# Will this change to a Trainium2 kernel pass its check?

The kernel runs 3 model parts in a row (bertl, mixerl, mpt1b) on the 8 cores of one Trainium2 chip. It is written with Tile and Bass and kept as a source tree under src/, which a build step joins into one file. The check builds it, runs it in the instruction-level simulator with the race detector on, and compares the outputs with a reference. The source before the change passes.

## The change

~~~diff
--- a/src/bertl/outproj.py
+++ b/src/bertl/outproj.py
@@ -3,6 +3,7 @@
 from src.common import norms
 from src.common.ctx import ALU
 from src.common.flip import flip_rows
+from src.common.layout import CHUNKS, Q
 from src.common.section import Section
 def _project(k, g, between):
     nc, a, s = k.nc, k.a, k.s
@@ -36,7 +37,7 @@
 def flip(k, g):
     a, s = k.a, k.s
     rows, pair = GROUPS[g][1], ROWS[g][3]
-    outs = [(slice(32 * c, 32 * c + 32), a[f"x1TA{c}"]) for c in range(3)] if g == "A" else [(slice(0, rows), a["x1TB"])]
+    outs = [(slice(Q * i, Q * j), a[f"x1TA{c}"]) for c, (i, j) in enumerate(CHUNKS)] if g == "A" else [(slice(0, rows), a["x1TB"])]
     marks = flip_rows(k, a["nrm" + g][:], rows, pair, [(part, out[:]) for part, out in outs])
     for (_, out), pieces in zip(outs, marks):
         for m in pieces:
--- a/src/bertl/plan.py
+++ b/src/bertl/plan.py
@@ -1,4 +1,5 @@
 from src.common.ctx import BF, F32
+from src.common.layout import CHUNKS
 PLAN = {
     "part": (4384, (128, 10, 2, 2), F32, 0, 1),
     "bv": (4544, (128, 128), BF, 0, 0),
@@ -40,10 +41,10 @@
 }
 for _i, _n in enumerate(("bo", "ga", "ba", "gm", "bm", "bd")):
     PLAN["r_" + _n] = (67584 + 2048 * _i, (96, 1024), BF, 0, 4 if _n in ("gm", "bm") else 2)
-for _i in range(3):
-    PLAN[f"x1TA{_i}"] = (206336 + 512 * _i, (128, 8, 32), BF, 1, 1)
-    PLAN[f"allxA{_i}"] = (88576 + 4096 * _i, (128, 8, 8, 32), BF, 0, 2)
-    PLAN[f"hidA{_i}"] = (203264 + 2048 * _i, (128, 4, 2, 128), BF, 2, 2)
+for _i, (_a, _b) in enumerate(CHUNKS):
+    PLAN[f"x1TA{_i}"] = (206336 + 256 * _a, (128, 8, 16 * (_b - _a)), BF, 1, 1)
+    PLAN[f"allxA{_i}"] = (88576 + 2048 * _a, (128, 8, 8, 16 * (_b - _a)), BF, 0, 2)
+    PLAN[f"hidA{_i}"] = (203264 + 1024 * _a, (128, 4, _b - _a, 128), BF, 2, 2)
 for _i in range(4):
     PLAN[f"p{_i}"] = (109056 + 2048 * _i, (128, 2, 512), BF, 1, 1)
 PLAN["ls"] = (117248, (128, 512), F32, 1, 1)
--- a/src/common/layout.py
+++ b/src/common/layout.py
@@ -2,6 +2,9 @@
 Q = 16
 ALL = ("core_a", "core_b", "hbm")
 GROUPS = [list(range(CORES))]
+CHUNKS = ((0, 1), (1, 2), (2, 4), (4, 6))
+def chunk(j):
+    return next((c, j - first) for c, (first, last) in enumerate(CHUNKS) if j < last)
 SHARDS = {
     "bertl_w_q": (None, ALL), "bertl_w_k": (None, ALL), "bertl_w_v": (None, ALL),
     "bertl_b_q": (ALL,), "bertl_b_k": (ALL,), "bertl_b_v": (ALL,),
--- a/src/common/mlp.py
+++ b/src/common/mlp.py
@@ -3,21 +3,32 @@
 def _pair(k):
     k.unit = (k.unit + 1) % 2
     return k.unit
-def up(k, w, x, hid, m, cols, col, wm=None):
+def _sum(k, bank, w, xs, wm, first, n):
+    kt = xs[0].shape[2]
+    for f in range(first, first + n):
+        rhs = xs[f // kt][:, :, f % kt, :]
+        mm = k.nc.tensor.matmul(bank, lhsT=w[:, f, wm * 128 : (wm + 1) * 128], rhs=rhs, start=f == 0, stop=f == kt * len(xs) - 1)
+    return mm
+def begin(k, w, xs, wm):
+    a, x, i = k.a, xs[0], _pair(k)
+    with Section(k, "up_begin") as s:
+        m = s.pe.mark(_sum(k, a.pairs[i][:, 0, : 8 * x.shape[3]], w, xs, wm, 0, x.shape[2]))
+        s.ends(m, w, x, a.pairs[i])
+    return i
+def up(k, w, x, hid, m, cols, col, wm=None, begun=None):
     nc, a = k.nc, k.a
-    i = _pair(k)
+    xs = x if isinstance(x, list) else [x]
+    i = _pair(k) if begun is None else begun
     wm = m if wm is None else wm
-    kt, n = x.shape[2], 8 * x.shape[3]
+    kt, n = xs[0].shape[2], 8 * xs[0].shape[3]
     with Section(k, "up") as s:
-        bank = a.pairs[i][:, 0, :n]
-        for f in range(kt):
-            mm = nc.tensor.matmul(bank, lhsT=w[:, f, wm * 128 : (wm + 1) * 128], rhs=x[:, :, f, :], start=f == 0, stop=f == kt - 1)
-        full = s.pe.mark(mm)
+        bank, first = a.pairs[i][:, 0, :n], 0 if begun is None else kt
+        full = s.pe.mark(_sum(k, bank, w, xs, wm, first, kt * len(xs) - first))
         s.act.wait(full)
         out = hid[:, m].rearrange("p j (r q) -> p r j q", q=16)
         b = cols[:, col + m : col + m + 1] if cols is not None else 0.0
         e = s.act.mark(nc.scalar.activation(out=out, in_=bank.rearrange("p (r j q) -> p r j q", r=8, q=16), func=ACT.Gelu_apprx_tanh, bias=b))
-        s.ends(full, w, x)
+        s.ends(full, w, *xs[begun is not None :])
         s.ends(e, a.pairs[i], hid, *([cols] if cols is not None else []))
 def down(k, w, hid, j, part):
     nc, a = k.nc, k.a
--- a/src/common/stream.py
+++ b/src/common/stream.py
@@ -49,10 +49,6 @@
     def open(self):
         self.gates += 1
         self.k.nc.tensor.nop().then_inc(self.gate_sem, 1)
-    def turn(self):
-        with self._section({}):
-            self.open()
-            self.k.nc.sync.wait_ge(self.gate_sem, self.gates)
     def later(self, src, columns, order=None):
         pieces = [iter(self._pieces(tensor, src, c0)) for tensor, c0 in columns]
         self.waiting += [next(pieces[i]) for i in order] if order else [x for p in pieces for x in p]
--- a/src/mixerl/channelnorm.py
+++ b/src/mixerl/channelnorm.py
@@ -1,6 +1,7 @@
 from src.common import norms
 from src.common.ctx import ALU
 from src.common.flip import flip_rows
+from src.common.layout import CHUNKS, Q
 from src.common.section import Section
 from src.mixerl.config import EPS
 def norm(k):
@@ -25,10 +26,10 @@
         s.ends(m, ln, a["n1"], a["x1m"])
 def flip(k):
     a = k.a
-    parts = [(slice(32 * i, 32 * i + 32), a[f"n1T{i}"][:]) for i in range(3)]
+    parts = [(slice(Q * first, Q * last), a[f"n1T{i}"][:]) for i, (first, last) in enumerate(CHUNKS)]
     with Section(k, "flip_c") as s:
         marks = flip_rows(k, a["n1"][:], 96, 3, parts)
-        for i in range(3):
+        for i in range(len(CHUNKS)):
             for m in marks[i]:
                 s.makes(m, a[f"n1T{i}"])
                 s.ends(m, a.pairs[3])
--- a/src/mixerl/plan.py
+++ b/src/mixerl/plan.py
@@ -1,4 +1,5 @@
 from src.common.ctx import BF, F32
+from src.common.layout import CHUNKS
 PLAN = {
     "wtu": (6144, (128, 6, 512), BF, 0, 3),
     "wtd": (12288, (128, 4, 768), BF, 0, 3),
@@ -16,10 +17,10 @@
     "n1": (196096, (96, 1024), BF, 3, 3),
     "y1": (204800, (96, 1024), BF, 4, 5),
 }
-for _i in range(3):
-    PLAN[f"n1T{_i}"] = (206848 + 512 * _i, (128, 8, 32), BF, 3, 4)
-    PLAN[f"alln{_i}"] = (88576 + 4096 * _i, (128, 8, 8, 32), BF, 3, 4)
-    PLAN[f"mhid{_i}"] = (109056 + 2048 * _i, (128, 4, 2, 128), BF, 4, 4)
+for _i, (_a, _b) in enumerate(CHUNKS):
+    PLAN[f"n1T{_i}"] = (206848 + 256 * _a, (128, 8, 16 * (_b - _a)), BF, 3, 4)
+    PLAN[f"alln{_i}"] = (88576 + 2048 * _a, (128, 8, 8, 16 * (_b - _a)), BF, 3, 4)
+    PLAN[f"mhid{_i}"] = (109056 + 1024 * _a, (128, 4, _b - _a, 128), BF, 4, 4)
 for _j, _at in enumerate((67584, 69632, 71680, 77824, 133632, 135680)):
     PLAN[f"mpart{_j}"] = (115200 + 2048 * _j, (128, 1024), BF, 4, 4)
     PLAN[f"mrp{_j}"] = (_at, (128, 1024), BF, 4, 4)
--- a/src/mpt1b/loads.py
+++ b/src/mpt1b/loads.py
@@ -1,5 +1,5 @@
 def up(k):
     k.stream.later(k.ins["mpt1b_w_up"], [(k.a["pwu0"], 0), (k.a["pwu1"], 512)])
 def down(k):
-    k.stream.later(k.ins["mpt1b_w_down"], [(k.a[f"pwd{i}"], 512 * i) for i in range(4)], [2, 2, 3, 0, 1, 0, 1, 0, 1, 0, 1, 2, 3, 2, 3, 3])
+    k.stream.later(k.ins["mpt1b_w_down"], [(k.a[f"pwd{i}"], 512 * i) for i in range(4)], [2, 2, 2, 2, 3, 0, 1, 0, 1, 0, 1, 0, 1, 3, 3, 3])
 
--- a/src/mpt1b/norm.py
+++ b/src/mpt1b/norm.py
@@ -18,11 +18,11 @@
                 mm = nc.tensor.matmul(bank[:, n * 64 : (n + 1) * 64], lhsT=a["pn"][:64, f : f + 128], rhs=a["ident"][:64, :64], start=True, stop=True)
             full = s.pe.mark(mm)
             src = bank.rearrange("p (f t two) -> p f t two", f=4, two=2)[:, :, :, 1]
-            dst = a["pnT"][:, 4 * half : 4 * half + 4, :]
+            dst = a[f"pnT{half}"][:]
             line = s.dve if half else s.act
             line.wait(full)
             e = line.mark(nc.vector.tensor_copy(out=dst, in_=src) if half else nc.scalar.copy(out=dst, in_=src))
-            s.makes(e, a["pnT"])
+            s.makes(e, a[f"pnT{half}"])
             s.ends(e, a.pairs[2])
         s.ends(full, a["pn"], a["ident"])
 
--- a/src/mpt1b/plan.py
+++ b/src/mpt1b/plan.py
@@ -1,16 +1,16 @@
 from src.common.ctx import BF, F32
 PLAN = {
     "odd": (6144, (128, 2, 128), BF, 4, 5),
-    "palln": (127488, (128, 8, 8, 32), BF, 4, 5),
     "fold0": (137728, (128, 512), F32, 4, 4),
     "fold1": (139776, (128, 512), F32, 4, 4),
     "phid": (96768, (128, 8, 2, 128), BF, 5, 5),
     "pn": (117248, (96, 1024), BF, 5, 5),
-    "pnT": (119296, (128, 8, 32), BF, 5, 5),
 }
 for _i, _at in enumerate((187904, 196096, 51200, 59392)):
     PLAN[f"pwd{_i}"] = (_at, (128, 8, 512), BF, 4, 5)
 for _i in range(2):
+    PLAN[f"palln{_i}"] = (127488 + 2048 * _i, (128, 8, 4, 32), BF, 4, 5)
+    PLAN[f"pnT{_i}"] = (119296 + 256 * _i, (128, 4, 32), BF, 5, 5)
     PLAN[f"pwu{_i}"] = (150016 + 16384 * _i, (128, 16, 512), BF, 2, 5)
 for _i in range(8):
     PLAN[f"prp{_i}"] = (100864 + 1024 * _i, (128, 512), BF, 5, 5)
--- a/src/schedule.py
+++ b/src/schedule.py
@@ -4,7 +4,7 @@
 from src.bertl import outproj, residual, secondnorm
 from src.bertl import plan as bertl_plan
 from src.bertl.attention import group_a, group_b
-from src.common import consts, gain, mlp, plan, rows, stream
+from src.common import consts, gain, layout, mlp, plan, rows, stream
 from src.common.arena import Arena, plan_of
 from src.common.ctx import Ctx
 from src.common.exchange import Link
@@ -58,7 +58,7 @@
     output.store(k, k.outs[i][rows, :], k.every[i][rows, :])
 def first_link(k):
     a = k.a
-    with Link(k, "attention", 5, [a[n][:] for n in ("recvA", "recvB", "allxA0", "allxA1", "allxA2")]) as link:
+    with Link(k, "attention", 6, [a[n][:] for n in ("recvA", "recvB", *(f"allxA{c}" for c in range(4)))]) as link:
         group_a(k)
         k.pid = k.nc.sync.partition_id()
         k.pid_both = k.nc.partition_id([EngineType.SP, EngineType.Activation])
@@ -66,7 +66,7 @@
         warm(k, 3, 3)
         outproj.project_a(k)
         group_b(k, lambda k: outproj.flip(k, "A"))
-        for c in range(3):
+        for c in range(4):
             link.gather(a[f"allxA{c}"][:], a[f"x1TA{c}"][:], "R p k t -> S p R k t")
         link.scatter(a["recvB"][:], a["mixB"][:], "R p S t -> S p R t")
         k.nc.scalar.preload_act_table_set("gelu_apprx_tanh_and_others")
@@ -78,23 +78,27 @@
     outs = [a[n][:] for n in ("allxB", *(f"rp{j}" for j in range(6)), "ht", "ot")]
     with Link(k, "tokens", 8, [*outs, k.every[0][0:768, :]]) as link:
         mpt1b_loads.up(k)
-        for m in range(4):
-            up(k, "wu", "allxA0", "hidA0", m, "bertl", drips=2 * (m == 3))
+        def units(c, ms, drips=0):
+            for m in ms:
+                up(k, "wu", f"allxA{c}", f"hidA{c}", m, "bertl", drips)
+        units(0, range(4))
+        units(1, range(4))
+        units(2, (0, 1), 3)
         outproj.project_b(k)
         k.stream.drip(4, opened=True)
-        for m in range(4):
-            up(k, "wu", "allxA1", "hidA1", m, "bertl", drips=1)
-        outproj.flip_b(k)
-        link.gather(a["allxB"][:], a["x1TB"][:], "R p k t -> S p R k t")
-        consts.columns(k, "vecs1", "cols1", 6)
-        consts.selectors(k)
-        residual.keep(k, "B")
+        units(2, (2, 3), 1)
         early = link.group(4)
         for j in range(6):
-            for m in {2: (0, 1), 3: (2, 3)}.get(j, ()):
-                up(k, "wu", "allxA2", "hidA2", m, "bertl")
-            down(k, "wd", f"hidA{j // 2}", j % 2, f"part{j}")
+            units(3, {2: (0, 1), 3: (2, 3)}.get(j, ()))
+            c, at = layout.chunk(j)
+            down(k, "wd", f"hidA{c}", at, f"part{j}")
             send_part(k, link, f"rp{j}", f"part{j}", early if j < 4 else None)
+            if j == 0:
+                outproj.flip_b(k)
+                link.gather(a["allxB"][:], a["x1TB"][:], "R p k t -> S p R k t")
+                consts.columns(k, "vecs1", "cols1", 6)
+                consts.selectors(k)
+                residual.keep(k, "B")
         for m in range(2):
             up(k, "wu", "allxB", "hidB", m, "bertl")
         secondnorm.add_kept(k, "A")
@@ -119,17 +123,15 @@
         link.scatter(a["ot"][:], a["o2"][:], "R (S q) j c -> S (j q) (R c)", hold=True, S=8, q=16)
 def third_link(k):
     a = k.a
-    outs = ("alln0", "alln1", "alln2", *(f"mrp{j}" for j in range(6)), *(f"rp{j}" for j in range(6, 10)), "palln")
-    with Link(k, "channels", 10, [*(a[n][:] for n in outs), k.every[0][768:1280, :], k.every[1][0:512, :]]) as link:
+    outs = (*(f"alln{c}" for c in range(4)), *(f"mrp{j}" for j in range(6)), *(f"rp{j}" for j in range(6, 10)), "palln0", "palln1")
+    with Link(k, "channels", 12, [*(a[n][:] for n in outs), k.every[0][768:1280, :], k.every[1][0:512, :]]) as link:
         down(k, "wd", "hidB", 2, "part8")
         channelnorm.norm(k)
-        k.stream.turn()
-        store_tiles(k, 0, 0, 3)
-        store_tiles(k, 0, 3, 6)
+        k.stream.drip(2)
         down(k, "wd", "hidB", 3, "part9")
         warm(k, 4, 0)
         channelnorm.flip(k)
-        for c in range(3):
+        for c in range(4):
             link.gather(a[f"alln{c}"][:], a[f"n1T{c}"][:], "R p k t -> S p R k t")
         channelnorm.keep(k)
         warm(k, 14, 0)
@@ -142,25 +144,32 @@
             if isinstance(name, tuple):
                 up(k, "cwu", f"alln{name[0]}", f"mhid{name[0]}", name[1], "mixerl", drips)
             else:
-                down(k, "cwd", f"mhid{name // 2}", name % 2, f"mpart{name}", drips)
+                c, at = layout.chunk(name)
+                down(k, "cwd", f"mhid{c}", at, f"mpart{name}", drips)
                 if name < 4:
                     send_part(k, link, f"mrp{name}", f"mpart{name}", early if name < 3 else None)
             for _ in range(n_folds):
                 fold.fold(k, next(folds))
         for c in range(2):
             for m in range(4):
-                unit((c, m), 1, drips=c)
-        unit((2, 0), 1, drips=1)
+                unit((c, m), 1)
+        for m in range(4):
+            unit((2, m), 1, drips=1 - m % 2)
+            if m % 2:
+                store_tiles(k, 0, m - 1, m + 1)
+        unit((3, 0), 1)
+        store_tiles(k, 0, 4, 6)
         for j in range(4):
-            unit(j, 1, drips=j < 3)
+            unit(j, j < 3, drips=j < 3)
         for m in range(1, 4):
-            unit((2, m), 1, drips=1)
+            unit((3, m), 0, drips=1)
         unit(4, 0, drips=1)
         finish.finish(k, 0, lambda made: norm.norm(k, made))
         unit(5, 0)
         secondnorm.add_kept(k, "B")
         norm.flip(k)
-        link.gather(a["palln"][:], a["pnT"][:], "R p k t -> S p R k t")
+        for h in range(2):
+            link.gather(a[f"palln{h}"][:], a[f"pnT{h}"][:], "R p k t -> S p R k t")
         last = link.group(2)
         for j in (4, 5):
             send_part(k, link, f"mrp{j}", f"mpart{j}", last)
@@ -175,8 +184,10 @@
     assert len(k.stream.waiting) <= 4
     copies = ((i, j, j + 1) for i, j in (*((1, j) for j in range(4)), *((0, j) for j in range(6, 10)), (1, 4), (1, 5)))
     with Link(k, "mpt", 15, [a[f"prp{i}"][:] for i in range(8)] + [k.every[1][512:768, :]] + [a[f"all_y2{p}{g}"][:] for p in "acb" for g in range(2)]) as link:
+        halves = [a[f"palln{h}"] for h in range(2)]
+        started = [mlp.begin(k, a["pwu0"], halves, m) for m in range(2)]
         for m in range(8):
-            mlp.up(k, a[f"pwu{m // 4}"], a["palln"], a["phid"], m, None, 0, wm=m % 4)
+            mlp.up(k, a[f"pwu{m // 4}"], halves, a["phid"], m, None, 0, wm=m % 4, begun=started[m] if m < 2 else None)
             k.stream.drip(m < 4)
             store_tiles(k, *next(copies))
             if m == 3:
~~~

## Review

The diff removes turn from src/common/stream.py, changes drip calls in src/schedule.py and reorders the mpt1b_w_down pieces in src/mpt1b/loads.py. This call reads the whole of the stream file named in that hunk. How are the gate semaphore, the queue order and the waiting list of weight pieces kept, and what did turn provide?

~~~text
$ cat -n src/common/stream.py | sed -n '1,75p'
1	HEAD, DRIP = 12, 4
2	class Stream:
3	    def __init__(self, k):
4	        self.k, self.n, self.waiting = k, 0, []
5	        self.rings = {n: [k.tc.alloc_semaphore(f"load{n}_{i}") for i in range(n)] for n in (HEAD, DRIP)}
6	        self.turns = dict.fromkeys(self.rings, 0)
7	        self.soft = k.tc.alloc_semaphore("load_soft")
8	        self.gate_sem, self.gates = k.tc.alloc_semaphore("gate"), 0
9	    def _next(self, ring, n=1):
10	        at = self.turns[ring]
11	        self.turns[ring] += n
12	        return [(at + i) % ring for i in range(n)]
13	    def _section(self, done):
14	        self.n += 1
15	        return self.k.tc.tile_critical(name=f"load{self.n}", done=done)
16	    def load(self, tensor, parts, queue=None):
17	        sem = self.soft if queue is self.k.nc.gpsimd else self.rings[HEAD][self._next(HEAD)[0]]
18	        with self._section({(sem, 16 * len(parts)): [tensor[:]]}):
19	            for out, src in parts:
20	                (queue or self.k.nc.sync).dma_start(out=out, in_=src).then_inc(sem, 16)
21	    def indirect(self, tensors, start):
22	        with self._section({(self.soft, 16): [t[:] for t in tensors]}):
23	            start().then_inc(self.soft, 16)
24	    def rows(self, pairs):
25	        sem = self.rings[HEAD][self._next(HEAD)[0]]
26	        with self._section({(sem, 16 * len(pairs)): [t[:] for t, _ in pairs]}):
27	            for tensor, src in pairs:
28	                self.k.nc.sync.dma_start(out=tensor[0:1, :], in_=src[:].unsqueeze(0)).then_inc(sem, 16)
29	    def _pieces(self, tensor, src, c0=0):
30	        kt, m = tensor.shape[1], tensor.shape[2]
31	        rows = src[:, c0 : c0 + m].rearrange("(k p) m -> p k m", p=128)
32	        step = max(1, 1024 // m)
33	        return [(tensor, tensor[:, i : i + step, :], rows[:, i : i + step, :]) for i in range(0, kt, step)]
34	    def _load(self, pieces, ring, gate=0):
35	        k, sems, counts, done = self.k, self.rings[ring], [0] * ring, {}
36	        with self._section(done):
37	            if gate:
38	                if gate > self.gates:
39	                    self.open()
40	                k.nc.sync.wait_ge(self.gate_sem, gate)
41	            for r, (tensor, out, src) in zip(self._next(ring, len(pieces)), pieces):
42	                if counts[r]:
43	                    k.nc.sync.wait_ge(sems[r], counts[r])
44	                k.nc.sync.dma_start(out=out, in_=src).then_inc(sems[r], 16)
45	                counts[r] += 16
46	                done.setdefault((sems[r], counts[r]), []).append(tensor[:])
47	    def weight(self, tensor, src):
48	        self._load(self._pieces(tensor, src), HEAD)
49	    def open(self):
50	        self.gates += 1
51	        self.k.nc.tensor.nop().then_inc(self.gate_sem, 1)
52	    def turn(self):
53	        with self._section({}):
54	            self.open()
55	            self.k.nc.sync.wait_ge(self.gate_sem, self.gates)
56	    def later(self, src, columns, order=None):
57	        pieces = [iter(self._pieces(tensor, src, c0)) for tensor, c0 in columns]
58	        self.waiting += [next(pieces[i]) for i in order] if order else [x for p in pieces for x in p]
59	    def drip(self, n=1, opened=False):
60	        if n and self.waiting:
61	            self._load(self.waiting[:n], DRIP, self.gates + (not opened))
62	            del self.waiting[:n]
~~~

Lines 34 to 62 answer: drip makes sync wait for a gate before its loads and opens that gate by a tensor nop, unless opened=True takes the one opened last; turn opened a gate and made sync wait for it without loading. Hazards to follow: drip counts, sync order, stores, and tile placement. From the schedule hunks, what is the old order of units, drips and stores in src/schedule.py, and where is the waiting list filled?

~~~text
$ cat -n src/schedule.py | sed -n '18,97p'
18	from src.mpt1b import config as mpt1b
19	from src.mpt1b import finish as mpt1b_finish
20	from src.mpt1b import fold, norm
21	from src.mpt1b import loads as mpt1b_loads
22	from src.mpt1b import plan as mpt1b_plan
23	def run(tc, ins, outs):
24	    k = Ctx(tc, ins, outs)
25	    k.a = Arena(tc.nc, plan_of([plan.PLAN, bertl_plan.PLAN, mixerl_plan.PLAN, mpt1b_plan.PLAN]))
26	    k.sems, k.stream = Sems(tc), stream.Stream(k)
27	    k.every = output.buffers(k)
28	    with tc.manual_schedule():
29	        tc.nc.scalar.preload_act_table_set("natural_log_exp_and_others")
30	        bertl_loads.head(k)
31	        rows.table(k)
32	        consts.matrices(k)
33	        bertl_loads.value_bias(k)
34	        consts.other_heads(k)
35	        bertl_loads.own_rows(k)
36	        mixerl_loads.rows(k)
37	        bertl_loads.rest(k)
38	        bertl_loads.vectors(k, "vecs1", mixerl.VECS)
39	        mixerl_loads.weights(k)
40	        rows.broadcast(k, *("r_" + n for n, _ in (*bertl_loads.ROWS, *mixerl_loads.ROWS)))
41	        first_link(k)
42	        second_link(k)
43	        third_link(k)
44	        fourth_link(k)
45	def up(k, w, x, hid, m, layer, drips=0):
46	    cols, col = ("cols0", bertl.COL["b_up"]) if layer == "bertl" else ("cols1", mixerl.COL["b_c0up"])
47	    mlp.up(k, k.a[w], k.a[x], k.a[hid], m, k.a[cols], col)
48	    k.stream.drip(drips)
49	def down(k, w, hid, j, part, drips=0):
50	    mlp.down(k, k.a[w], k.a[hid], j, k.a[part])
51	    k.stream.drip(drips)
52	def send_part(k, link, dst, src, group=None):
53	    link.scatter(k.a[dst][:], k.a[src][:], "R (S q) n -> S (R q) n", group=group, S=8)
54	def rows_out(k, link, i, first, last, src):
55	    output.gather_rows(link, k.every[i][128 * first : 128 * last, :], src)
56	def store_tiles(k, i, first, last):
57	    rows = slice(128 * first, 128 * last)
58	    output.store(k, k.outs[i][rows, :], k.every[i][rows, :])
59	def first_link(k):
60	    a = k.a
61	    with Link(k, "attention", 5, [a[n][:] for n in ("recvA", "recvB", "allxA0", "allxA1", "allxA2")]) as link:
62	        group_a(k)
63	        k.pid = k.nc.sync.partition_id()
64	        k.pid_both = k.nc.partition_id([EngineType.SP, EngineType.Activation])
65	        link.scatter(a["recvA"][:], a["mixA"][:], "R p S t -> S p R t")
66	        warm(k, 3, 3)
67	        outproj.project_a(k)
68	        group_b(k, lambda k: outproj.flip(k, "A"))
69	        for c in range(3):
70	            link.gather(a[f"allxA{c}"][:], a[f"x1TA{c}"][:], "R p k t -> S p R k t")
71	        link.scatter(a["recvB"][:], a["mixB"][:], "R p S t -> S p R t")
72	        k.nc.scalar.preload_act_table_set("gelu_apprx_tanh_and_others")
73	        warm(k, 8, 0)
74	        residual.biases(k)
75	        residual.keep(k, "A")
76	def second_link(k):
77	    a = k.a
78	    outs = [a[n][:] for n in ("allxB", *(f"rp{j}" for j in range(6)), "ht", "ot")]
79	    with Link(k, "tokens", 8, [*outs, k.every[0][0:768, :]]) as link:
80	        mpt1b_loads.up(k)
81	        for m in range(4):
82	            up(k, "wu", "allxA0", "hidA0", m, "bertl", drips=2 * (m == 3))
83	        outproj.project_b(k)
84	        k.stream.drip(4, opened=True)
85	        for m in range(4):
86	            up(k, "wu", "allxA1", "hidA1", m, "bertl", drips=1)
87	        outproj.flip_b(k)
88	        link.gather(a["allxB"][:], a["x1TB"][:], "R p k t -> S p R k t")
89	        consts.columns(k, "vecs1", "cols1", 6)
90	        consts.selectors(k)
91	        residual.keep(k, "B")
92	        early = link.group(4)
93	        for j in range(6):
94	            for m in {2: (0, 1), 3: (2, 3)}.get(j, ()):
95	                up(k, "wu", "allxA2", "hidA2", m, "bertl")
96	            down(k, "wd", f"hidA{j // 2}", j % 2, f"part{j}")
97	            send_part(k, link, f"rp{j}", f"part{j}", early if j < 4 else None)
~~~

The same question continues from the hunks on third_link and the mpt link. Which order of fold counts, drips, store_tiles and link calls did the old third_link have, and what bounds the waiting list at its end in src/schedule.py?

~~~text
$ cat -n src/schedule.py | sed -n '98,177p'
98	        for m in range(2):
99	            up(k, "wu", "allxB", "hidB", m, "bertl")
100	        secondnorm.add_kept(k, "A")
101	        for tiles in ([0, 1, 2, 3], [4], [5]):
102	            secondnorm.add_up(k, "A", tiles)
103	        secondnorm.second_norm(k, "A")
104	        rows_out(k, link, 0, 0, 3, a["y0A"][0:48])
105	        tokennorm.norm(k)
106	        link.scatter(a["ht"][:], a["h"][:], "R (j q) (S c) -> S (R q) j c", hold=True, S=8, q=16)
107	        rows_out(k, link, 0, 3, 6, a["y0A"][48:96])
108	        for m in range(2, 4):
109	            up(k, "wu", "allxB", "hidB", m, "bertl", drips=2)
110	        warm(k, 4, 0)
111	        for j in (6, 7):
112	            down(k, "wd", "hidB", j - 6, f"part{j}")
113	        mpt1b_loads.down(k)
114	        gain.fold(k, "cwu", "cols1", mixerl.COL["g_c0"], mixerl.COL["b_c0"], mixerl.COL["b_c0up"], 0)
115	        k.stream.drip(2)
116	        warm(k, 5, 0)
117	        tokenmix.up(k)
118	        tokenmix.down(k)
119	        link.scatter(a["ot"][:], a["o2"][:], "R (S q) j c -> S (j q) (R c)", hold=True, S=8, q=16)
120	def third_link(k):
121	    a = k.a
122	    outs = ("alln0", "alln1", "alln2", *(f"mrp{j}" for j in range(6)), *(f"rp{j}" for j in range(6, 10)), "palln")
123	    with Link(k, "channels", 10, [*(a[n][:] for n in outs), k.every[0][768:1280, :], k.every[1][0:512, :]]) as link:
124	        down(k, "wd", "hidB", 2, "part8")
125	        channelnorm.norm(k)
126	        k.stream.turn()
127	        store_tiles(k, 0, 0, 3)
128	        store_tiles(k, 0, 3, 6)
129	        down(k, "wd", "hidB", 3, "part9")
130	        warm(k, 4, 0)
131	        channelnorm.flip(k)
132	        for c in range(3):
133	            link.gather(a[f"alln{c}"][:], a[f"n1T{c}"][:], "R p k t -> S p R k t")
134	        channelnorm.keep(k)
135	        warm(k, 14, 0)
136	        behind = link.group(4)
137	        for j in range(6, 10):
138	            send_part(k, link, f"rp{j}", f"part{j}", behind)
139	        early = link.group(3)
140	        folds = iter(range(16))
141	        def unit(name, n_folds, drips=0):
142	            if isinstance(name, tuple):
143	                up(k, "cwu", f"alln{name[0]}", f"mhid{name[0]}", name[1], "mixerl", drips)
144	            else:
145	                down(k, "cwd", f"mhid{name // 2}", name % 2, f"mpart{name}", drips)
146	                if name < 4:
147	                    send_part(k, link, f"mrp{name}", f"mpart{name}", early if name < 3 else None)
148	            for _ in range(n_folds):
149	                fold.fold(k, next(folds))
150	        for c in range(2):
151	            for m in range(4):
152	                unit((c, m), 1, drips=c)
153	        unit((2, 0), 1, drips=1)
154	        for j in range(4):
155	            unit(j, 1, drips=j < 3)
156	        for m in range(1, 4):
157	            unit((2, m), 1, drips=1)
158	        unit(4, 0, drips=1)
159	        finish.finish(k, 0, lambda made: norm.norm(k, made))
160	        unit(5, 0)
161	        secondnorm.add_kept(k, "B")
162	        norm.flip(k)
163	        link.gather(a["palln"][:], a["pnT"][:], "R p k t -> S p R k t")
164	        last = link.group(2)
165	        for j in (4, 5):
166	            send_part(k, link, f"mrp{j}", f"mpart{j}", last)
167	        rows_out(k, link, 1, 0, 4, a["y1"][0:64])
168	        mpt1b_finish.odd_rows(k)
169	        secondnorm.add_up(k, "B", [6, 7, 8, 9])
170	        secondnorm.second_norm(k, "B")
171	        rows_out(k, link, 0, 6, 10, a["y0B"][:])
172	        warm(k, 4, 0)
173	def fourth_link(k):
174	    a = k.a
175	    assert len(k.stream.waiting) <= 4
176	    copies = ((i, j, j + 1) for i, j in (*((1, j) for j in range(4)), *((0, j) for j in range(6, 10)), (1, 4), (1, 5)))
177	    with Link(k, "mpt", 15, [a[f"prp{i}"][:] for i in range(8)] + [k.every[1][512:768, :]] + [a[f"all_y2{p}{g}"][:] for p in "acb" for g in range(2)]) as link:
~~~

Lines 79 to 119 and the diff show the drips of the changed second link sum to 3+3+4+1+1+2+2 = 16 before drip(2) at line 115. If pwu0 and pwu1 hold 16 pieces, that drip now takes pwd2 pieces earlier, so bytes at 51200 matter. Which tiles of src/bertl/plan.py, opened by the plan hunk, lie at 51200 to 67584, 88576 and 203264 to 208000?

~~~text
$ cat -n src/bertl/plan.py | sed -n '1,60p'
1	from src.common.ctx import BF, F32
2	PLAN = {
3	    "part": (4384, (128, 10, 2, 2), F32, 0, 1),
4	    "bv": (4544, (128, 128), BF, 0, 0),
5	    "neg": (4800, (128, 10, 2), F32, 0, 0),
6	    "wo": (34816, (128, 8, 1024), BF, 0, 2),
7	    "hidB": (38912, (128, 4, 4, 128), BF, 3, 3),
8	    "wu": (51200, (128, 8, 512), BF, 0, 3),
9	    "wd": (59392, (128, 4, 1024), BF, 0, 3),
10	    "recvA": (86016, (128, 8, 96), BF, 0, 1),
11	    "recvB": (87552, (128, 8, 64), BF, 0, 2),
12	    "y0B": (86016, (64, 1024), BF, 4, 5),
13	    "allxB": (100864, (128, 8, 8, 64), BF, 0, 3),
14	    "xT0": (129536, (128, 8, 640), BF, 0, 0),
15	    "xT1": (139776, (128, 8, 640), BF, 0, 0),
16	    "s": (133632, (128, 1024), F32, 1, 3),
17	    "t": (137728, (128, 1024), F32, 1, 3),
18	    "s2": (141824, (128, 1024), F32, 1, 4),
19	    "t2": (145920, (128, 1024), F32, 2, 4),
20	    "wq": (150016, (128, 8, 128), BF, 0, 0),
21	    "wk": (152064, (128, 8, 128), BF, 0, 0),
22	    "wv": (154112, (128, 8, 128), BF, 0, 0),
23	    "q0": (156160, (128, 1280), BF, 0, 1),
24	    "q1": (158720, (128, 1280), BF, 0, 1),
25	    "k0": (161280, (128, 1280), BF, 0, 1),
26	    "k1": (163840, (128, 1280), BF, 0, 1),
27	    "v": (168960, (128, 10, 256), BF, 0, 1),
28	    "nm": (174080, (128, 10, 128), BF, 0, 1),
29	    "mixA": (176640, (128, 8, 96), BF, 0, 1),
30	    "mixB": (178176, (128, 8, 64), BF, 0, 1),
31	    "xbA": (183808, (96, 1024), F32, 0, 1),
32	    "xbB": (187904, (64, 1024), F32, 0, 2),
33	    "xoA": (202240, (96, 1024), BF, 0, 1),
34	    "xoB": (204288, (64, 1024), BF, 0, 1),
35	    "nrmB": (192000, (64, 1024), BF, 1, 2),
36	    "nrmA": (196096, (96, 1024), BF, 1, 1),
37	    "r_bab": (198144, (96, 1024), F32, 0, 2),
38	    "x1TB": (202240, (128, 8, 64), BF, 2, 2),
39	    "y0A": (209408, (96, 1024), BF, 2, 4),
40	}
41	for _i, _n in enumerate(("bo", "ga", "ba", "gm", "bm", "bd")):
42	    PLAN["r_" + _n] = (67584 + 2048 * _i, (96, 1024), BF, 0, 4 if _n in ("gm", "bm") else 2)
43	for _i in range(3):
44	    PLAN[f"x1TA{_i}"] = (206336 + 512 * _i, (128, 8, 32), BF, 1, 1)
45	    PLAN[f"allxA{_i}"] = (88576 + 4096 * _i, (128, 8, 8, 32), BF, 0, 2)
46	    PLAN[f"hidA{_i}"] = (203264 + 2048 * _i, (128, 4, 2, 128), BF, 2, 2)
47	for _i in range(4):
48	    PLAN[f"p{_i}"] = (109056 + 2048 * _i, (128, 2, 512), BF, 1, 1)
49	PLAN["ls"] = (117248, (128, 512), F32, 1, 1)
50	PLAN["rec"] = (119296, (128, 512), F32, 1, 1)
51	for _j in range(10):
52	    PLAN[f"x{_j}"] = (109056 + 2048 * _j, (128, 1024), BF, 0, 0)
53	for _j in range(6):
54	    PLAN[f"part{_j}"] = (109056 + 2048 * _j, (128, 1024), BF, 2, 3)
55	    PLAN[f"rp{_j}"] = (121344 + 2048 * _j, (128, 1024), BF, 1, 3)
56	for _j in range(4):
57	    PLAN[f"part{6 + _j}"] = (43008 + 2048 * _j, (128, 1024), BF, 3, 4)
58	    PLAN[f"rp{6 + _j}"] = (100864 + 2048 * _j, (128, 1024), BF, 4, 4)
~~~

Printed plan lines 8 and 9 put wu at 51200 and wd at 59392, the offsets of pwd2 and pwd3, so the reuse of wu and wd bytes after lines 109 and 129 must be guarded. The other hazard is the Link counts 6 and 12 and a gather inside group(4). How does src/common/exchange.py, imported as Link beside the schedule hunk, count, group and order its transfers?

~~~text
$ cat -n src/common/exchange.py | sed -n '1,80p'
1	from src.common import layout
2	class Link:
3	    def __init__(self, k, name, sends, outs):
4	        self.k, self.name, self.n = k, name, 0
5	        self.guard = k.tc.collective(replica_groups=layout.GROUPS, shared_outs=outs, sems=sends)
6	    def __enter__(self):
7	        self.cc = self.guard.__enter__()
8	        self.k.link = self
9	        return self
10	    def __exit__(self, *exc):
11	        assert exc[0] or self.n == len(self.cc.sems), (self.name, self.n)
12	        return self.guard.__exit__(*exc)
13	    def group(self, n):
14	        self.n += 1
15	        return Group(self.cc.sems[self.n - 1], n)
16	    def _send(self, out, in_, hold, group, **word):
17	        group = group or self.group(1)
18	        inc = self.cc.remote_dma_broadcast_einops(out, in_, remote_sem=group.sem, **word)
19	        if group.add(inc, [out]) and hold is not None:
20	            self.cc.wait_inc(group.sem, group.total, acquire=group.outs, block_collective=hold)
21	        return group
22	    def landed(self, group):
23	        self.cc.wait_inc(group.sem, group.total, acquire=group.outs, block_collective=True)
24	    def scatter(self, out, in_, pattern, hold=False, group=None, **sizes):
25	        return self._send(out, in_, hold, group, rearrange=pattern, sizes=sizes or None)
26	    def gather(self, out, in_, pattern, hold=False, group=None, **sizes):
27	        return self._send(out, in_, hold, group, repeat=pattern, sizes=sizes or None)
28	class Group:
29	    def __init__(self, sem, n):
30	        self.sem, self.left, self.total, self.outs = sem, n, 0, []
31	    def add(self, inc, outs):
32	        self.left -= 1
33	        self.total += inc
34	        self.outs += outs
35	        return self.left == 0
~~~

The Link lines close the counts for a send with one group each: the first link has 1+4+1 = 6, matching its 6. Lines 19, 20 and 31 to 35 show that a group's wait, unless hold is None, comes with its last member. The early pwd2 load still rests on how memory over wu is handed on. How does Arena in src/common/arena.py, imported beside the schedule hunk, allocate tiles with first and last phases and order reuse?

~~~text
$ cat -n src/common/arena.py | sed -n '1,80p'
1	from src.common.ctx import BF, F32, I32
2	BASE = 16512
3	SIZE = 212800
4	BYTES = {BF: 2, F32: 4, I32: 4}
5	def plan_of(layers):
6	    plan = {}
7	    for rows in layers:
8	        for name, row in rows.items():
9	            assert name not in plan, name
10	            plan[name] = row
11	    return plan
12	def check(plan):
13	    spans = []
14	    for name, (off, shape, dt, first, last) in plan.items():
15	        size = BYTES[dt]
16	        for n in shape[1:]:
17	            size *= n
18	        assert off % 32 == 0 and off + size <= SIZE, (name, off, size)
19	        spans.append((off, off + size, first, last, name))
20	    spans.sort()
21	    for i, (lo, hi, first, last, name) in enumerate(spans):
22	        for lo2, hi2, first2, last2, name2 in spans[i + 1 :]:
23	            if lo2 >= hi:
24	                break
25	            assert last < first2 or last2 < first, f"{name} [{lo}, {hi}) and {name2} [{lo2}, {hi2}) share bytes in one phase"
26	class Arena:
27	    def __init__(self, nc, plan):
28	        check(plan)
29	        self.nc, self.plan, self.placed = nc, plan, {}
30	        self.pairs = [nc.alloc_psum_tensor(f"pair{i}", [128, 2, 512], F32) for i in range(4)]
31	    def __getitem__(self, name):
32	        if name not in self.placed:
33	            off, shape, dt, _, _ = self.plan[name]
34	            self.placed[name] = self.nc.alloc_sbuf_tensor_at(name, list(shape), dt, offset=BASE + off)
35	        return self.placed[name]
36	    def bank(self, i):
37	        return self.pairs[i // 2][:, i % 2, :]
~~~

Lines 21 to 25 assert that no two tiles share bytes in one phase, and lines 31 to 35 place tiles at fixed addresses, so the order of reuse has to come from elsewhere; wu (0 to 3) and pwd2 (4 to 5) pass that assertion. Those lines do not show the waits. Does Section in src/common/section.py, imported by the hunk files, register each read and write so that a pwd2 load waits for wu and up_begin waits for its pair?

~~~text
$ cat -n src/common/section.py | sed -n '1,60p'
1	class Line:
2	    def __init__(self, section, eng, sem):
3	        self.section, self.eng, self.sem, self.n, self.seen = section, eng, sem, 0, {}
4	    def mark(self, inst):
5	        inst.then_inc(self.sem, 1)
6	        self.n += 1
7	        return self, self.n
8	    def wait(self, *marks):
9	        for m in marks:
10	            if isinstance(m, list):
11	                self.wait(*m)
12	            elif m is not None and m[0].section is self.section and self.seen.get(m[0], 0) < m[1]:
13	                self.eng.wait_ge(m[0].sem, m[1])
14	                self.seen[m[0]] = m[1]
15	    def last(self):
16	        return (self, self.n) if self.n else None
17	class Sems:
18	    def __init__(self, tc):
19	        names = ("pe", "act", "dve", "pool")
20	        self.sets = [{n: tc.alloc_semaphore(f"{n}_{i}") for n in names} for i in range(3)]
21	        self.turn = 0
22	    def take(self):
23	        self.turn += 1
24	        return self.sets[self.turn % len(self.sets)]
25	class Section:
26	    def __init__(self, k, name):
27	        self.k, self.name = k, name
28	    def __enter__(self):
29	        nc, sems = self.k.nc, self.k.sems.take()
30	        self.pe = Line(self, nc.tensor, sems["pe"])
31	        self.act = Line(self, nc.scalar, sems["act"])
32	        self.dve = Line(self, nc.vector, sems["dve"])
33	        self.pool = Line(self, nc.gpsimd, sems["pool"])
34	        self.done, self.sole, self.rest = {}, set(), []
35	        self.k.s = self
36	        self.guard = self.k.tc.tile_critical(name=self.name, done=self.done)
37	        self.guard.__enter__()
38	        return self
39	    def ends(self, mark, *tensors):
40	        if mark[0].section is self:
41	            self.rest.append((mark, tensors))
42	    def makes(self, mark, *tensors):
43	        self.sole.add((mark[0], mark[1]))
44	        self._list(mark, tensors)
45	    def _list(self, mark, tensors):
46	        self.done.setdefault((mark[0].sem, mark[1]), []).extend(t[:] for t in tensors)
47	    def __exit__(self, *exc):
48	        if exc[0] is None:
49	            for (line, n), tensors in self.rest:
50	                if (line, n) in self.sole:
51	                    if (line, line.n) in self.sole:
52	                        line.wait(line.last())
53	                        line.mark(line.eng.nop())
54	                    n = line.n
55	                self._list((line, n), tensors)
56	            for line in (self.pe, self.act, self.dve, self.pool):
57	                if line.n:
58	                    self.done.setdefault((line.sem, line.n), [])
59	        return self.guard.__exit__(*exc)
~~~

Lines 36 to 59 show that Section names the semaphore values after which tensors are free or made and passes them to tile_critical as done; the waits before a section are not shown there. Where does the library define tile_critical and its handling of done, so that it can be read whether acquisition and semaphore reuse wait for earlier sections?

~~~text
$ grep -rnE 'def (tile_critical|manual_schedule|collective|wait_inc|remote_dma_broadcast_einops)|tile_critical\(.*done|manual_schedule.*(wait|order|address)|done=' lib/concourse
(library or docs, not printed)
~~~

The search pointed to lib/concourse/tile_rust.pyi line 849 for tile_critical, with a comment on waits at line 673, and to lib/concourse/tile.py lines 2027 and 2110 for collective slots. Reading the stub first: does tile_critical acquire every touched address after the earlier section's done values, and how is a semaphore taken by a second section?

~~~text
$ cat -n lib/concourse/tile_rust.pyi | sed -n '849,925p'
(library or docs, not printed)
~~~

The stub gave signatures and did not answer how done orders reuse. For wu, PE order is visible instead: the up calls at lines 108 and 109 of src/schedule.py precede the gate nop that line 115 opens. The changed second link also announces the wait for the allxB gather while the early group is open, so the waits stand out of the numerical order of their semaphores. Does wait_inc, found at lib/concourse/tile.py line 727, forbid that or tie its wait to earlier sends?

~~~text
$ cat -n lib/concourse/tile.py | sed -n '727,800p'
(library or docs, not printed)
~~~

By the wait_inc text in tile.py, a wait without block_collective on a slot that is not a kept semaphore executes nothing itself; the text also warns of a deadlock where a crossbar transpose is scheduled after the wait and a transfer of the awaited set comes after that transpose. Old drips at lines 82 to 115 sum to 16. Does src/ hold other drip or turn calls, wu or wd uses, stale tile names, or a DMA transpose?

~~~text
$ grep -rnE 'stream\.drip|\.turn\(|"pnT|"palln|"alln[^{]|"x1TA|f"n1T|"w[ud]"|transpose|def store|def flip_rows' src
src/mpt1b/norm.py:21:            dst = a["pnT"][:, 4 * half : 4 * half + 4, :]
src/mpt1b/norm.py:25:            s.makes(e, a["pnT"])
src/mpt1b/plan.py:4:    "palln": (127488, (128, 8, 8, 32), BF, 4, 5),
src/mpt1b/plan.py:9:    "pnT": (119296, (128, 8, 32), BF, 5, 5),
src/bertl/plan.py:8:    "wu": (51200, (128, 8, 512), BF, 0, 3),
src/bertl/plan.py:9:    "wd": (59392, (128, 4, 1024), BF, 0, 3),
src/bertl/plan.py:44:    PLAN[f"x1TA{_i}"] = (206336 + 512 * _i, (128, 8, 32), BF, 1, 1)
src/bertl/outproj.py:39:    outs = [(slice(32 * c, 32 * c + 32), a[f"x1TA{c}"]) for c in range(3)] if g == "A" else [(slice(0, rows), a["x1TB"])]
src/bertl/attention.py:76:                gain.apply(k, "wu", "cols0", COL["g_a"], COL["b_up"], 7)
src/bertl/loads.py:29:    for n, src in (("wo", "w_o"), ("wu", "w_up"), ("wd", "w_down")):
src/schedule.py:48:    k.stream.drip(drips)
src/schedule.py:51:    k.stream.drip(drips)
src/schedule.py:56:def store_tiles(k, i, first, last):
src/schedule.py:70:            link.gather(a[f"allxA{c}"][:], a[f"x1TA{c}"][:], "R p k t -> S p R k t")
src/schedule.py:82:            up(k, "wu", "allxA0", "hidA0", m, "bertl", drips=2 * (m == 3))
src/schedule.py:84:        k.stream.drip(4, opened=True)
src/schedule.py:86:            up(k, "wu", "allxA1", "hidA1", m, "bertl", drips=1)
src/schedule.py:95:                up(k, "wu", "allxA2", "hidA2", m, "bertl")
src/schedule.py:96:            down(k, "wd", f"hidA{j // 2}", j % 2, f"part{j}")
src/schedule.py:99:            up(k, "wu", "allxB", "hidB", m, "bertl")
src/schedule.py:109:            up(k, "wu", "allxB", "hidB", m, "bertl", drips=2)
src/schedule.py:112:            down(k, "wd", "hidB", j - 6, f"part{j}")
src/schedule.py:115:        k.stream.drip(2)
src/schedule.py:122:    outs = ("alln0", "alln1", "alln2", *(f"mrp{j}" for j in range(6)), *(f"rp{j}" for j in range(6, 10)), "palln")
src/schedule.py:124:        down(k, "wd", "hidB", 2, "part8")
src/schedule.py:126:        k.stream.turn()
src/schedule.py:129:        down(k, "wd", "hidB", 3, "part9")
src/schedule.py:133:            link.gather(a[f"alln{c}"][:], a[f"n1T{c}"][:], "R p k t -> S p R k t")
src/schedule.py:163:        link.gather(a["palln"][:], a["pnT"][:], "R p k t -> S p R k t")
src/schedule.py:179:            mlp.up(k, a[f"pwu{m // 4}"], a["palln"], a["phid"], m, None, 0, wm=m % 4)
src/schedule.py:180:            k.stream.drip(m < 4)
src/common/flip.py:1:def flip_rows(k, src, rows, pair, parts, *after):
src/common/output.py:7:def store(k, out, src, act=False):
src/mixerl/channelnorm.py:28:    parts = [(slice(32 * i, 32 * i + 32), a[f"n1T{i}"][:]) for i in range(3)]
src/mixerl/channelnorm.py:33:                s.makes(m, a[f"n1T{i}"])
src/mixerl/plan.py:20:    PLAN[f"n1T{_i}"] = (206848 + 512 * _i, (128, 8, 32), BF, 3, 4)
~~~

The grep shows stream.drip only in src/schedule.py (lines 48, 51, 84, 115, 180), turn only at line 126, all stale names inside diff hunks, and no line with transpose. The 16-piece count holds. Still open is the split into slices of 16 and 32 rows. Does flip_rows in src/common/flip.py, named by both flip hunks, handle four unequal parts with complete marks?

~~~text
$ cat -n src/common/flip.py | sed -n '1,50p'
1	def flip_rows(k, src, rows, pair, parts, *after):
2	    nc, a, s = k.nc, k.a, k.s
3	    banks, full = [a.pairs[pair][:, half, : 4 * rows] for half in range(2)], []
4	    for half in range(2):
5	        s.pe.wait(k.free[2 * pair + half], *after)
6	        for n in range(4):
7	            f = 4 * half + n
8	            mm = nc.tensor.matmul(banks[half][:, n * rows : (n + 1) * rows], lhsT=src[:, f * 128 : (f + 1) * 128], rhs=a["ident"][:rows, :rows], start=True, stop=True)
9	        full.append(s.pe.mark(mm))
10	    marks = []
11	    for part, out in parts:
12	        marks.append([])
13	        for half, line in enumerate((s.act, s.dve)):
14	            line.wait(full[half])
15	            dst, psum = out[:, 4 * half : 4 * half + 4], banks[half].rearrange("p (n t) -> p n t", n=4)[:, :, part]
16	            if len(dst.shape) > 3:
17	                psum = psum.rearrange("p n (c t) -> p n c t", c=dst.shape[2])
18	            inst = nc.vector.tensor_copy(out=dst, in_=psum) if half else nc.scalar.copy(out=dst, in_=psum)
19	            k.free[2 * pair + half] = line.mark(inst)
20	            marks[-1].append(k.free[2 * pair + half])
21	    return marks
~~~

The flip lines answer the split: lines 11 to 20 copy each slice from both halves and mark both copies, so parts of 16 or 32 columns are handled. Still unread are store in src/common/output.py, the inner handling of done in the library, and the collective slot limit. Does the check accept the changed kernel?

## Verdict

1. The change splits exchanges into four chunks and two halves, starts two mpt sums early, moves stores, and moves weight drips.
2. Bytes: per-unit offsets of 256, 2048 and 1024 keep each family's old total span and phases; palln0/1 and pnT0/1 fill their old ranges.
3. Drips: pwu0 and pwu1 give 8+8 pieces. Changed drips before line 115 are 3+3+4+1+1+2+2 = 16, so line 115 takes two pwd2 pieces over wu (51200). Lines 108 and 109 use wu last; the gate nop stands behind them on PE. The third link's drip(2) takes the other two pwd2 pieces. The first pwd3 piece, over wd (59392), comes in unit (2,0), after line 129. Three pieces remain, within the assertion of 4.
4. Sends: 1+4+1 = 6; 4+1+1+1+2+1+1+1 = 12 if each rows_out takes one slot. The allxB gather inside the open early group has its own semaphore, and its wait, on a slot that is not kept and without block_collective, executes nothing itself.
5. Early sums: begin uses kt = 4 for half 0, up continues at f = 4 in the same pair; two begins toggle two pairs, so the third unit returns to the first after its release is registered.
6. Flip copies and marks every slice. Folds total 8+4+1+3 = 16.
7. Open: store's queue, done's inner rules and the slot limit. They likely hold; the pwd3-over-wd risk weighs most and is closed.

Forecast: passes.

## The check

~~~text
tile_stack_bertl_mixerl_mpt1b.py: 41 modules, 1466 lines
Relative error of output 0 in the simulator: 3.098e-03
Relative error of output 1 in the simulator: 4.506e-03
Relative error of output 2 in the simulator: 5.263e-03
1 passed
~~~

## What the pass rests on

The check passed with errors of at most 5.263e-03, but a pass does not show which order carries it. With the changed drip counts, 16 before line 115 and then two drips of 2 before the down call for part9, the load order in src/mpt1b/loads.py decides which tile is overwritten before part9 reads wd. Does exchanging the fourth and fifth entries, 2 and 3, make the check fail there?

The four leading entries 2 keep both early drip(2) loads inside pwd2, over wu at 51200, which has had its last use. With the fourth and fifth entries exchanged, the third link's drip(2) loads a pwd3 piece of 2 * 512 * 2 = 2048 bytes at 59392, the first 2048 of wd, before the down section for part9 reads wd. That section should then find bytes last written through pwd3 where it reads wd, so the kernel should fail with a bad read.

~~~diff
--- a/src/mpt1b/loads.py
+++ b/src/mpt1b/loads.py
@@ -1,5 +1,5 @@
 def up(k):
     k.stream.later(k.ins["mpt1b_w_up"], [(k.a["pwu0"], 0), (k.a["pwu1"], 512)])
 def down(k):
-    k.stream.later(k.ins["mpt1b_w_down"], [(k.a[f"pwd{i}"], 512 * i) for i in range(4)], [2, 2, 2, 2, 3, 0, 1, 0, 1, 0, 1, 0, 1, 3, 3, 3])
+    k.stream.later(k.ins["mpt1b_w_down"], [(k.a[f"pwd{i}"], 512 * i) for i in range(4)], [2, 2, 2, 3, 2, 0, 1, 0, 1, 0, 1, 0, 1, 3, 3, 3])
 
~~~

Bad read: the simulator stops in the down section for part9, at a matmul reading wd, with a message that its bytes are potentially conflicting with pwd3, likely on several or all workers.

~~~text
tile_stack_bertl_mixerl_mpt1b.py: 41 modules, 1466 lines
E   concourse.bass_interp.WorkerFailure: Worker process crashed during simulation: 1 (exit code 1), 2 (exit code 1), 3 (exit code 1), 4 (exit code 1), 5 (exit code 1), 6 (exit code 1), 7 (exit code 1)
E   Worker 1 raised RuntimeError: Attempt to read data for sbuf tensor timed_kernel/wd_304 (id: 46) accessed memory that's potentially conflicting with
E     - timed_kernel/pwd3_1985 (debug: Some(OpDebugInfo(OpDebugInfoData { op_name: None, tensorizer_id: None, filename: Some("tile_stack_bertl_mixerl_mpt1b.py"), lineno: Some(474), bass_funcname: Some("common_arena__Arena.__getitem__"), kernel_name: Some("test_tile_stack_bertl_mixerl_mpt1b:timed_kernel"), 
E    [len(self.mem_ids) = 200]
E   caused by RuntimeError: in instruction I-2206: OpDebugInfo(OpDebugInfoData { op_name: None, tensorizer_id: None, filename: Some("tile_stack_bertl_mixerl_mpt1b.py"), lineno: Some(878), bass_funcname: Some("common_mlp__down"), kernel_name: Some("test_tile_stack_bertl_mixerl_mpt1b:timed_kernel"), 
E   (The other workers' errors are in this exception's `raised`, and on stderr.)
1 failed
~~~

## Why

In src/bertl/plan.py wd starts at 59392, and src/mpt1b/plan.py places pwd3 there too. In the changed source all pieces of pwu0 and pwu1 have been taken when the drip(2) that src/ has at line 115 and the drip(2) between the down calls for part8 and part9 take four more. The four leading entries 2 in src/mpt1b/loads.py make these pwd2 pieces, over wu, whose last up call stands earlier. The run with entries four and five exchanged put a pwd3 piece among them and failed: mlp's down read wd bytes potentially conflicting with pwd3. The runs do not isolate the rest of the change, such as the four chunks or up_begin. In these versions, the kernel held where every pwd3 load followed the down call for part9 in program order and failed where one preceded it.

Read before the verdict: src/common/stream.py:1-75, src/schedule.py:18-97, src/schedule.py:98-177, src/bertl/plan.py:1-60, src/common/exchange.py:1-80, src/common/arena.py:1-80, src/common/section.py:1-60, lib/concourse/tile_rust.pyi:849-925, lib/concourse/tile.py:727-800, src/common/flip.py:1-50.
